# Will this change to a Trainium2 kernel pass its check?

The kernel runs 3 model parts in a row (falcon, hunyuan, whisper) on the 8 cores of one Trainium2 chip. It is written with Tile and Bass and kept as a source tree under src/, which a build step joins into one file. The check builds it, runs it in the instruction-level simulator with the race detector on, and compares the outputs with a reference. The source before the change passes.

## The change

~~~diff
--- a/src/common/exchange.py
+++ b/src/common/exchange.py
@@ -1,4 +1,6 @@
-from src.common.types import GROUPS
+from concourse.replica_groups import get_hbm_peer
+from src.common.types import ENG, GROUPS
+SLOTS = 128
 class Exchange:
     def __init__(self, env):
         self.env, self.tc = env, env.tc
@@ -13,4 +15,16 @@
         self.run([(out, in_, {"repeat": pattern})], stream)
     def all_to_all(self, out, in_, pattern="R p S f -> S p R f", stream=None):
         self.run([(out, in_, {"rearrange": pattern})], stream)
+    def swap_pair(self, moves, stream=None):
+        outs = [out for out, _ in moves]
+        with self.tc.collective(replica_groups=GROUPS, shared_outs=outs, sems=1, stream=stream) as cc:
+            engines = set()
+            for arm in self.tc.SwitchCoreId([ENG.Pool], n=SLOTS):
+                peer = get_hbm_peer(arm.pa)
+                for out, in_ in moves:
+                    cc.remote_dma(out, in_, remote_sem=cc.sems[0], pid=peer.peer_pid, routing_id=peer.peer_routing_id,
+                                  dma_engine_mask=peer.peer_dma_mask)
+                engines.add(peer.peer_dma_mask.bit_count())
+            cc.wait_inc(cc.sems[0], engines.pop() * len(moves), acquire=outs)
+            assert not engines
 
--- a/src/falcon/stages.py
+++ b/src/falcon/stages.py
@@ -18,17 +18,19 @@
         env, plan, ins = self.env, self.plan, self.env.ins
         span = plan.rest.again()
         n1 = Norm1(env, span)
-        xs = [n1.fetch(i) for i in range(2)]
-        env.stream.pump("f_wk1")
-        xs.append(n1.fetch(2))
-        env.stream.pump("f_wv1")
-        xs += [n1.fetch(i) for i in range(3, 5)]
         cols = self.cols = columns(env, "f_vec", [
             ("g_a", ins["falcon_g_a"], 128), ("b_a", ins["falcon_b_a"], 128), ("b_q", ins["falcon_b_q"], 128),
             ("b_k", ins["falcon_b_k"], 128), ("b_up", ins["falcon_b_up"], 128)], plan.small, span, 7)
         cols["b_q8"] = env.tile("f_bq8", [128, 2], F32, plan.small)[:]
         env.nc.vector.tensor_scalar_mul(cols["b_q8"], cols["b_q"], qkv.SCALE)
+        xs = [n1.fetch(0)]
+        env.stream.pump("f_wq0")
+        xs.append(n1.fetch(1))
+        env.stream.pump("f_wk1")
+        xs.append(n1.fetch(2))
         bv = row(env, "f_bv", ins["falcon_b_v"], plan.small)
+        env.stream.pump("f_wv1")
+        xs += [n1.fetch(i) for i in range(3, 5)]
         constant_rows(env, plan, span.sub(10 * 1024 + 128))
         h_at = [span.take(KD * 256 * 2) for _ in range(2)]
         for g, (i0, n) in enumerate(GROUPS):
--- a/src/hunyuan/ffn.py
+++ b/src/hunyuan/ffn.py
@@ -3,8 +3,8 @@
 from src.common.types import ALU, BF, F32
 from src.hunyuan.config import CHUNKS, D, KD, MH
 class Part:
-    def __init__(self, env, name, n, x, gate, y, stream):
-        self.env, self.name, self.n, self.x, self.gate, self.y, self.stream = env, name, n, x, gate, y, stream
+    def __init__(self, env, name, n, x, gate, y):
+        self.env, self.name, self.n, self.x, self.gate, self.y = env, name, n, x, gate, y
     def gather(self, h_t, first, span):
         env = self.env
         self.bytes = span.sub(9 * KD * self.n * 2 + 64)
@@ -12,7 +12,7 @@
         mine = env.tile(self.name + "_mine", [128, KD, self.n], BF, span)
         self.h = env.tile(self.name + "_hall", [128, 8, KD, self.n], BF, span)
         env.nc.gpsimd.tensor_copy(mine[:], h_t[:, :, first:first + self.n])
-        env.exchange.gather(self.h[:].rearrange("p r k t -> p r (k t)"), mine[:].rearrange("p k t -> p (k t)"), stream=self.stream)
+        env.exchange.gather(self.h[:].rearrange("p r k t -> p r (k t)"), mine[:].rearrange("p k t -> p (k t)"))
     def up(self, bias, groups, span, banks):
         env, n = self.env, 8 // groups
         w = env.stream.take("h_wup")
@@ -23,7 +23,7 @@
             hid = self.hid[:, :, n * g * self.n:n * (g + 1) * self.n]
             ffn.up(env, lambda k, m: w[:, k, 128 * m:128 * m + 128], KD, MH, self.h, cores, hid, bias, banks)
             self.pieces.append((hid, lambda send, j, cores=cores: send[:, cores, j, :], lambda ps: ps.rearrange("p (r t) -> p r t", t=self.n)))
-    def down(self, bias, chunks, span, banks, sum_banks):
+    def down(self, bias, chunks, span, banks, sum_banks, stream=None):
         env, n = self.env, self.n
         size, slots = max(c for _, c in chunks) * n * 8 * 2, self.bytes.again() if len(chunks) > 1 else span
         at = [slots.take(size) for _ in range(4 if len(chunks) > 1 else 2)]
@@ -35,7 +35,7 @@
             env.nc.vector.tensor_tensor(t, ps, self.gate[0:n, c], ALU.mult)
             env.nc.vector.tensor_tensor(self.y[:, c], t, self.x[0:n, c], ALU.add)
         for m0, count in chunks:
-            sums.run(self.pieces, m0, count, slice(0, n), close, banks, sum_banks, self.stream)
+            sums.run(self.pieces, m0, count, slice(0, n), close, banks, sum_banks, stream)
 ALL_CHUNKS = ((0, D // 128),)
 assert NEXT + MORE == 96 and CHUNKS
 
--- a/src/hunyuan/stages.py
+++ b/src/hunyuan/stages.py
@@ -105,24 +105,26 @@
         norm_turn(env, self.h_t, self.x1[:], EPS, self.mod[4], self.mod[3], temp, "h_n3", (6, 7))
         self.x_more = env.tile("h_x_more", [MORE, D], F32, span)
         env.nc.gpsimd.dma_start(out=self.x_more[:], in_=self.x1[NEXT:OWN, :])
-    def feed_forward(self, part, first, groups, chunks, span, banks, sum_banks):
-        part.gather(self.h_t, first, span)
-        part.up(self.b_up, groups, span, banks)
-        part.down(self.b_down, chunks, span, banks, sum_banks)
     def feed_next(self, y, span, banks, sum_banks):
         self.y_next = y
-        self.feed_forward(Part(self.env, "h_next", NEXT, self.x1, self.gates[1], y, None), 0, 1, ALL_CHUNKS, span, banks, sum_banks)
+        part = Part(self.env, "h_next", NEXT, self.x1, self.gates[1], y)
+        part.gather(self.h_t, 0, span)
+        part.up(self.b_up, 1, span, banks)
+        part.down(self.b_down, ALL_CHUNKS, span, banks, sum_banks)
     def feed_more(self, span, banks, sum_banks, stream):
         self.y_more = self.env.tile("h_y_more", [MORE, D], BF, span)
-        part = Part(self.env, "h_more", MORE, self.x_more, self.gates[1], self.y_more, stream)
-        self.feed_forward(part, NEXT, 2, CHUNKS, span, banks, sum_banks)
+        part = Part(self.env, "h_more", MORE, self.x_more, self.gates[1], self.y_more)
+        part.gather(self.h_t, NEXT, span)
+        part.up(self.b_up, 2, span, banks)
+        part.down(self.b_down, CHUNKS, span, banks, sum_banks, stream)
         self.env.stream.done("h_wup", *[f"h_wdn{m}" for m in range(0, MH, 2)])
-    def store(self, stream=None):
+    def collect(self, stream):
         env = self.env
-        every = env.nc.dram_tensor("hunyuan_every", [8, OWN, D], BF, addr_space="Shared")
-        env.exchange.run([(every[:, 0:NEXT, :], self.y_next[:], {"repeat": "R p f -> S R p f"}),
-                          (every[:, NEXT:OWN, :], self.y_more[:], {"repeat": "R p f -> S R p f"})], stream)
+        self.every = env.nc.dram_tensor("hunyuan_every", [8, OWN, D], BF, addr_space="Shared")
+        env.exchange.run([(self.every[:, 0:NEXT, :], self.y_next[:], {"repeat": "R p f -> S R p f"}),
+                          (self.every[:, NEXT:OWN, :], self.y_more[:], {"repeat": "R p f -> S R p f"})], stream)
+    def store(self):
         for block in BLOCKS[0:2]:
-            dst, src = rows_in_order(every, *block, D)(env.outs[1])
-            env.nc.sync.dma_start(out=dst, in_=src)
+            dst, src = rows_in_order(self.every, *block, D)(self.env.outs[1])
+            self.env.nc.sync.dma_start(out=dst, in_=src)
 
--- a/src/schedule.py
+++ b/src/schedule.py
@@ -14,8 +14,8 @@
 from src.whisper import plan as whisper_plan
 from src.whisper.config import D as WD, T as WT
 from src.whisper.stages import Whisper
-SBUF = 191 * 1024
-CONST, HAND, KEEP, RING = 2560, 4096, 27 * 1024, 62 * 1024
+SBUF = 212736
+CONST, HAND, KEEP, RING = 2560, 5632, 27 * 1024, 62 * 1024
 def run(tc, ins, outs):
     pools = tc.sbuf_pool(name="sbuf", bufs=1), tc.psum_pool(name="psum", bufs=1)
     with pools[0] as sbuf, pools[1] as psum, tc.manual_schedule(engines={ENG.SP}):
@@ -29,7 +29,7 @@
         work = span.sub(span.left, "work")
         env.stream.plan(falcon_plan.qkv_loads(ins) + falcon_plan.out_loads(ins))
         env.stream.plan(falcon_plan.ffn_loads(ins) + hunyuan_plan.loads(ins))
-        env.stream.plan(whisper_plan.loads_before(ins) + whisper_plan.loads(ins))
+        env.stream.plan(whisper_plan.loads(ins))
         falcon, hunyuan = Falcon(env, work.again()), Hunyuan(env, keep)
         falcon.projections()
         falcon.attention(hunyuan.fetch)
@@ -40,26 +40,23 @@
         falcon.up()
         falcon.down_first(hand_over.again())
         hunyuan.attention_input(falcon.y[0:OWN, 0:D], Span(work.end - 12 * 1024, 12 * 1024), free.again())
-        falcon.down_later((0, 1, 2, 3), (4, 5), "late")
+        falcon.down_later((0, 1, 2, 3), (4, 5), None)
+        tail = Span(work.end - 8 * 1024, 8 * 1024)
         hunyuan.attention(Span(free.end, work.end - 12 * 1024 - free.end))
+        whisper = Whisper(env, Span(work.start, free.end - work.start))
+        whisper.fetch(falcon.plan.att.end - 8 * 1024, tail.start)
+        spot = Span(hunyuan.work.end - 12 * 1024, 12 * 1024)
+        whisper.before(spot, (6, 7))
+        hunyuan.cross_attention()
+        hunyuan.norm3(hunyuan.work.again(), falcon.plan.att.end - 8 * 1024)
         falcon.store()
-        hunyuan.cross_attention()
-        hunyuan.norm3(hunyuan.work.again(), free.again())
-        span = Span(hunyuan.work.start + 11 * 1024, hunyuan.work.end - hunyuan.work.start - 11 * 1024)
-        hunyuan.feed_next(env.tile("h_y_next", [NEXT, D], BF, hand_over.again()), free.again(), (0, 1, 2), (3, 4, 5))
-        hunyuan.feed_more(span.again(), (0, 1, 2), (3, 4), "late")
-        hunyuan.store("late")
-        late = work.again()
-        x = whisper_input(env, hunyuan.y_next, late)
-        whisper = Whisper(env, late.sub(26 * 1024))
-        whisper.before(late.again_from(), (0, 1, 2, 3, 4, 5))
-        whisper.run(x, late)
-def whisper_input(env, y, span):
-    mine = env.nc.dram_tensor("whisper_mine", [NEXT, WD], BF)
-    every = env.nc.dram_tensor("whisper_every", [8, NEXT, WD], BF)
-    env.nc.sync.dma_start(out=mine[:, :], in_=y[:, 0:WD])
-    env.exchange.gather(every[:, :, :], mine[:, :], "R p f -> S R p f")
-    x = env.tile("w_x", [WT, WD], BF, span)
-    env.nc.sync.dma_start(out=x[:], in_=every[:, :, :].rearrange("r t c -> (r t) c"))
-    return x
+        parts = Span(hunyuan.work.start + 11 * 1024, 40 * 1024)
+        hunyuan.feed_next(env.tile("h_y_next", [NEXT, D], BF, hand_over.start), parts.sub(10752), (0, 1, 2), (3, 4, 5))
+        x = env.tile("w_x", [WT, WD], BF, hand_over.start + D * 2)
+        env.exchange.gather(x[:], hunyuan.y_next[:, 0:WD], "R p f -> S (R p) f")
+        hunyuan.feed_more(parts, (6, 7), (6, 7), "late")
+        hunyuan.collect("late")
+        late = Span(parts.end, work.end - parts.end)
+        whisper.run(x, Span(hunyuan.keep.start, 8192 + 5760), late)
+        hunyuan.store()
 
--- a/src/whisper/config.py
+++ b/src/whisper/config.py
@@ -4,6 +4,7 @@
 KD, MH = D // 128, HID // 8 // 128
 MEM = 1536
 R_TILES = MEM // 128
+HALF = MEM // 2
 EPS = 1e-5
 SCALE = 0.125
 N4 = D // 4
--- a/src/whisper/cross_kv.py
+++ b/src/whisper/cross_kv.py
@@ -1,34 +1,35 @@
 from src.common.turn import turn_all
 from src.common.types import BF, F32
 from src.common.vectors import add_row, row
-from src.whisper.config import CHUNKS, D, E, G, HEADS, KD, MEM, R_TILES
-def run(env, b_ck, k_t, v, temp, banks):
+from src.whisper.config import CHUNKS, D, E, G, HALF, HEADS, KD, R_TILES
+def inputs(env, temp):
+    return row(env, "w_bcv", env.ins["whisper_b_cv"], temp)
+def run(env, b_cv, b_ck, k_t, v, temp, banks):
     nc, ins = env.nc, env.ins
-    b_cv = row(env, "w_bcv", ins["whisper_b_cv"], temp)
-    nc.vector.memset(k_t[E:E + 2, :, :], 1.0)
-    nc.vector.memset(v[:], 1.0)
-    mem_at = [temp.take(D * 2) for _ in range(4)]
-    mem_t = env.tile("w_mem_t", [128, KD, MEM], BF, temp)
+    nc.gpsimd.memset(k_t[E:E + 2, :, :], 1.0)
+    nc.gpsimd.memset(v[:], 1.0)
+    mem_at, mem_t_at = [temp.take(D * 2) for _ in range(2)], [temp.take(D * 2) for _ in range(2)]
     w_ck, w_cv = env.stream.take("w_wck"), env.stream.take("w_wcv")
-    for j in range(R_TILES):
-        m = env.tile("w_mem", [128, D], BF, mem_at[j % 4])
+    for j in range(R_TILES // 2):
+        m = env.tile("w_mem", [128, D], BF, mem_at[j % 2])
+        mem_t = env.tile("w_mem_t", [128, KD, 128], BF, mem_t_at[j % 2])
         env.stream.load(m[:], ins["whisper_mem"][128 * j:128 * j + 128, :])
-        cols = slice(128 * j, 128 * j + 128)
-        turn_all(env, mem_t[:, :, cols], m, 128, 128, KD, banks[0:2])
-        ps = env.bank("w_cv_ps", [128, G], F32, banks[2 + j % 2])
+        turn_all(env, mem_t, m, 128, 128, KD, banks[0:1])
+        ps = env.bank("w_cv_ps", [128, G], F32, banks[1])
         add_row(env, ps[:], b_cv[:], 128)
         for k in range(KD):
-            nc.tensor.matmul(ps[:], mem_t[:, k, cols], w_cv[:, k, :], start=False, stop=k == KD - 1)
+            nc.tensor.matmul(ps[:], mem_t[:, k, :], w_cv[:, k, :], start=False, stop=k == KD - 1)
         env.evac.copy(v[:, j, :, 0:E], ps[:].rearrange("p (h e) -> p h e", h=HEADS))
-        if j % 4 < 3:
-            continue
-        cols = slice(128 * (j - 3), 128 * (j + 1))
+        cols = slice(128 * j, 128 * j + 128)
         for c, (at, width) in enumerate(CHUNKS):
-            ps = env.bank("w_ck_ps", [128, 512], F32, banks[4 + c % 2])
+            ps = env.bank("w_ck_ps", [128, 128], F32, banks[c % 2])
             for k in range(KD):
-                nc.tensor.matmul(ps[0:width, :], w_ck[:, k, at:at + width], mem_t[:, k, cols], start=k == 0, stop=k == KD - 1)
+                nc.tensor.matmul(ps[0:width, :], w_ck[:, k, at:at + width], mem_t[:, k, :], start=k == 0, stop=k == KD - 1)
             for i in range(width // E):
                 p = slice(E * i, E * i + E)
                 env.evac.affine(k_t[0:E, at // E + i, cols], ps[p, :], 1.0, b_ck[p, c:c + 1])
-    env.stream.done("w_wck", "w_wcv")
+    half = R_TILES // 2
+    moves = [(k_t[0:E, i, HALF:], k_t[0:E, i, 0:HALF]) for i in range(HEADS)]
+    moves.append((v[:, half:, :, :].rearrange("p j h e -> p (j h e)"), v[:, 0:half, :, :].rearrange("p j h e -> p (j h e)")))
+    env.exchange.swap_pair(moves, "late")
 
--- a/src/whisper/plan.py
+++ b/src/whisper/plan.py
@@ -4,7 +4,7 @@
 SPEC = {
     **{f"whisper_w_{n}": (None, QUAD) for n in ("q", "k", "v", "cq", "ck", "cv")},
     **{f"whisper_b_{n}": (QUAD,) for n in ("q", "k", "v", "cq", "ck", "cv")},
-    "whisper_w_up": (None, ALL), "whisper_b_up": (ALL,), "whisper_w_down": (ALL, None), "whisper_b_down": (ALL,),
+    "whisper_mem": ("hbm", None), "whisper_w_up": (None, ALL), "whisper_b_up": (ALL,), "whisper_w_down": (ALL, None), "whisper_b_down": (ALL,),
 }
 def loads_before(ins):
     return [rows(f"w_w{n}", ins[f"whisper_w_{n}"], 0, KD) for n in ("ck", "cv")]
--- a/src/whisper/stages.py
+++ b/src/whisper/stages.py
@@ -1,13 +1,16 @@
 from src.common.norms import norm_turn
 from src.common.types import BF, F32
 from src.common.vectors import columns, row, rows_of
-from src.whisper import cross, cross_kv, ffn, self_attn, wide
+from src.whisper import cross, cross_kv, ffn, plan, self_attn, wide
 from src.whisper.config import D, E, EPS, G, HEADS, K_AUG, KD, MEM, R_TILES, SCALE, T, V_W
 class Whisper:
     def __init__(self, env, keep):
         self.env, self.keep = env, keep
         self.k_t = env.tile("w_ck_t", [128, HEADS, MEM], BF, keep)
         self.v = env.tile("w_cv", [128, R_TILES, HEADS, V_W], BF, keep)
+    def fetch(self, k_at, v_at):
+        for load, at in zip(plan.loads_before(self.env.ins), (k_at, v_at)):
+            self.env.stream.side(load, at)
     def before(self, temp, banks):
         env, ins = self.env, self.env.ins
         vec = [(n, ins[f"whisper_{n}"], 128) for n in ("g_a", "b_a", "g_c", "b_c", "g_m", "b_m")]
@@ -18,43 +21,42 @@
         one = columns(env, "w_bck1", [("b", cb[256:G], 64)], self.keep, temp, banks[0])["b"]
         env.nc.vector.tensor_copy(b_ck[:, 0:2], two)
         env.nc.vector.tensor_copy(b_ck[:, 2:3], one)
-        cross_kv.run(env, b_ck[:], self.k_t, self.v, temp, banks)
-    def run(self, x, work):
+        cross_kv.run(env, cross_kv.inputs(env, temp), b_ck[:], self.k_t, self.v, temp, banks)
+    def run(self, x, keep, span):
         env, ins, nc, cols = self.env, self.env.ins, self.env.nc, self.cols
-        x1, x2 = (env.tile(n, [T, D], F32, work) for n in ("w_x1", "w_x2"))
-        span = work.sub(work.left)
-        rest = span.again()
-        bias = rows_of(env, "w_bqkv", [ins[f"whisper_b_{n}"] for n in "qkv"], rest)
-        b_o, b_cq, b_co, b_up, b_down = (row(env, f"w_b{n}", ins[f"whisper_b_{n}"], rest) for n in ("o", "cq", "co", "up", "down"))
-        q_t, k_t = (env.tile(n, [128, HEADS, T], BF, rest) for n in ("w_q", "w_k"))
-        v = env.tile("w_v", [T, HEADS, V_W], BF, rest)
-        mix = env.tile("w_mix", [T, HEADS, E], BF, rest)
-        h = env.tile("w_h", [128, KD, T], BF, rest)
-        nc.vector.memset(v[:], 1.0)
-        temp = rest.sub(rest.left)
-        norm_turn(env, h, x, EPS, cols["g_a"], cols["b_a"], temp.again(), "w_n", (6, 7))
+        x1 = env.tile("w_x1", [T, D], F32, keep)
+        b_cq, b_up, b_down = (row(env, f"w_b{n}", ins[f"whisper_b_{n}"], keep) for n in ("cq", "up", "down"))
+        bias = rows_of(env, "w_bqkv", [ins[f"whisper_b_{n}"] for n in "qkv"], span)
+        b_o, b_co = (row(env, f"w_b{n}", ins[f"whisper_b_{n}"], span) for n in ("o", "co"))
+        q_t, k_t = (env.tile(n, [128, HEADS, T], BF, keep) for n in ("w_q", "w_k"))
+        v = env.tile("w_v", [T, HEADS, V_W], BF, keep)
+        mix = env.tile("w_mix", [T, HEADS, E], BF, keep)
+        h = env.tile("w_h", [128, KD, T], BF, keep)
+        nc.gpsimd.memset(v[:], 1.0)
+        temp = span.sub(span.left)
+        norm_turn(env, h, x, EPS, cols["g_a"], cols["b_a"], temp.again(), "w_n", (4, 5))
         ps = self_attn.project(env, h, env.stream.take("w_wqkv"), bias, 3, (0, 1, 2))
         env.stream.done("w_wqkv")
         t = temp.again()
         self_attn.to_rows(env, q_t, ps[0], SCALE, t, 3)
         self_attn.to_rows(env, k_t, ps[1], 1.0, t, 4)
         env.evac.copy(v[:, :, 0:E], ps[2][:].rearrange("p (h e) -> p h e", h=HEADS))
-        self_attn.attend(env, q_t, k_t, v, mix, t, (5, 6, 7))
+        self_attn.attend(env, q_t, k_t, v, mix, t, (5, 3, 4))
         t = temp.again()
         wide.project(env, "o", wide.gather_mix(env, mix, t, 4), b_o, x, x1, (0, 1, 2, 3))
-        norm_turn(env, h, x1[:], EPS, cols["g_c"], cols["b_c"], temp.again(), "w_n", (6, 7))
+        norm_turn(env, h, x1[:], EPS, cols["g_c"], cols["b_c"], temp.again(), "w_n", (4, 5))
         t = temp.again()
         q_t = env.tile("w_cq", [128, HEADS, T], BF, t)
         ps = self_attn.project(env, h, env.stream.take("w_wcq"), b_cq, 1, (0,))
         env.stream.done("w_wcq")
         self_attn.to_rows(env, q_t, ps[0], SCALE, t, 4)
-        cross.attend(env, q_t, self.k_t, self.v, mix, t, 1, 4, (5, 6), 7)
+        cross.attend(env, q_t, self.k_t, self.v, mix, t, 1, 4, (0, 4), 5)
         t = temp.again()
-        wide.project(env, "co", wide.gather_mix(env, mix, t, 4), b_co, x1, x2, (0, 1, 2, 3))
-        norm_turn(env, h, x2[:], EPS, cols["g_m"], cols["b_m"], temp.again(), "w_n", (6, 7))
+        wide.project(env, "co", wide.gather_mix(env, mix, t, 4), b_co, x1, x1, (0, 1, 2, 3))
+        norm_turn(env, h, x1[:], EPS, cols["g_m"], cols["b_m"], temp.again(), "w_n", (4, 5))
         t = temp.again()
         y = env.tile("w_y", [T, D], BF, t)
-        ffn.run(env, h, b_up, b_down, x2, y, t, (0, 1, 2, 3))
+        ffn.run(env, h, b_up, b_down, x1, y, t, (0, 1, 2, 3))
         env.nc.sync.dma_start(out=env.outs[2][:, :], in_=y[:])
         assert K_AUG == E + 2
 
~~~

## Review

The diff moves spans, reuses h_y_next's neighbourhood and adds swap_pair. Where does src/schedule.py place free, hand_over, keep, work and the late stream, and in which order do the stages run around the changed hunk?

~~~text
$ cat -n src/schedule.py | sed -n '1,66p'
1	from src.common.arena import Arena, Span
2	from src.common.consts import Consts
3	from src.common.env import Env
4	from src.common.evac import Evac
5	from src.common.exchange import Exchange
6	from src.common.owners import NEXT
7	from src.common.stream import Stream
8	from src.common.types import BF, ENG
9	from src.falcon import plan as falcon_plan
10	from src.falcon.stages import Falcon
11	from src.hunyuan import plan as hunyuan_plan
12	from src.hunyuan.config import D, OWN
13	from src.hunyuan.stages import Hunyuan
14	from src.whisper import plan as whisper_plan
15	from src.whisper.config import D as WD, T as WT
16	from src.whisper.stages import Whisper
17	SBUF = 191 * 1024
18	CONST, HAND, KEEP, RING = 2560, 4096, 27 * 1024, 62 * 1024
19	def run(tc, ins, outs):
20	    pools = tc.sbuf_pool(name="sbuf", bufs=1), tc.psum_pool(name="psum", bufs=1)
21	    with pools[0] as sbuf, pools[1] as psum, tc.manual_schedule(engines={ENG.SP}):
22	        env = Env(tc, ins, outs, Arena(sbuf, psum))
23	        span = Span(0, SBUF, "sbuf")
24	        env.consts = Consts(env, span.sub(CONST, "constants"))
25	        env.exchange, env.evac = Exchange(env), Evac(env)
26	        env.stream = Stream(env, span.sub(RING, "ring"))
27	        hand_over = span.sub(HAND, "hand-over")
28	        keep = span.sub(KEEP, "what does not depend on the layer before")
29	        work = span.sub(span.left, "work")
30	        env.stream.plan(falcon_plan.qkv_loads(ins) + falcon_plan.out_loads(ins))
31	        env.stream.plan(falcon_plan.ffn_loads(ins) + hunyuan_plan.loads(ins))
32	        env.stream.plan(whisper_plan.loads_before(ins) + whisper_plan.loads(ins))
33	        falcon, hunyuan = Falcon(env, work.again()), Hunyuan(env, keep)
34	        falcon.projections()
35	        falcon.attention(hunyuan.fetch)
36	        falcon.output()
37	        falcon.send()
38	        free = Span(falcon.plan.att.start, 16896)
39	        hunyuan.before(free.again(), (6, 7))
40	        falcon.up()
41	        falcon.down_first(hand_over.again())
42	        hunyuan.attention_input(falcon.y[0:OWN, 0:D], Span(work.end - 12 * 1024, 12 * 1024), free.again())
43	        falcon.down_later((0, 1, 2, 3), (4, 5), "late")
44	        hunyuan.attention(Span(free.end, work.end - 12 * 1024 - free.end))
45	        falcon.store()
46	        hunyuan.cross_attention()
47	        hunyuan.norm3(hunyuan.work.again(), free.again())
48	        span = Span(hunyuan.work.start + 11 * 1024, hunyuan.work.end - hunyuan.work.start - 11 * 1024)
49	        hunyuan.feed_next(env.tile("h_y_next", [NEXT, D], BF, hand_over.again()), free.again(), (0, 1, 2), (3, 4, 5))
50	        hunyuan.feed_more(span.again(), (0, 1, 2), (3, 4), "late")
51	        hunyuan.store("late")
52	        late = work.again()
53	        x = whisper_input(env, hunyuan.y_next, late)
54	        whisper = Whisper(env, late.sub(26 * 1024))
55	        whisper.before(late.again_from(), (0, 1, 2, 3, 4, 5))
56	        whisper.run(x, late)
57	def whisper_input(env, y, span):
58	    mine = env.nc.dram_tensor("whisper_mine", [NEXT, WD], BF)
59	    every = env.nc.dram_tensor("whisper_every", [8, NEXT, WD], BF)
60	    env.nc.sync.dma_start(out=mine[:, :], in_=y[:, 0:WD])
61	    env.exchange.gather(every[:, :, :], mine[:, :], "R p f -> S R p f")
62	    x = env.tile("w_x", [WT, WD], BF, span)
63	    env.nc.sync.dma_start(out=x[:], in_=every[:, :, :].rearrange("r t c -> (r t) c"))
64	    return x
~~~

The order of stages and spans is printed: CONST 2560, RING 63488, then hand-over, keep and work, with the late stream in down_later. The names falcon.plan.att.end, hunyuan.keep and hunyuan.work come from Hunyuan and Falcon. Which tiles does Hunyuan put in keep and work (diff hunk on src/hunyuan/stages.py)?

~~~text
$ cat -n src/hunyuan/stages.py | sed -n '1,80p'
1	from src.common.arena import Span
2	from src.common.norms import norm_turn
3	from src.common.owners import BLOCKS, MORE, NEXT, rows_in_order
4	from src.common.turn import turn_all
5	from src.common.types import ALU, BF, F32
6	from src.common.vectors import add_row, columns, row, rows_of
7	from src.hunyuan import cross, cross_kv, modulate, plan, qkv
8	from src.hunyuan.config import CHUNKS, D, E, EPS, HEADS, K_AUG, KD, MEM, MH, MINE, N4, OWN, ROOT, SCALE, T, TILES, V_W
9	from src.hunyuan.ffn import ALL_CHUNKS, Part
10	from src.hunyuan.self_attn import SelfAttention
11	class Hunyuan:
12	    def __init__(self, env, keep):
13	        self.env, self.small = env, keep.sub(1024)
14	        self.keep = keep.sub(keep.left)
15	    def fetch(self, temp):
16	        env, ins = self.env, self.env.ins
17	        w_mod, w_ckv = plan.loads_before(ins)
18	        env.stream.side(w_ckv, temp)
19	        self.text = cross_kv.inputs(env, temp)
20	        self.cond = modulate.inputs(env, temp)
21	        env.stream.side(w_mod, self.keep.start)
22	    def before(self, temp, banks):
23	        env, ins, keep = self.env, self.env.ins, self.keep
24	        span = temp.again()
25	        g = columns(env, "h_gain", [(n, ins[f"hunyuan_g_{n}"], E) for n in ("qn", "kn", "cqn", "ckn")], self.small, span, banks[0])
26	        for n in g:
27	            env.nc.vector.tensor_scalar_mul(g[n], g[n], ROOT * (SCALE if "q" in n else 1.0))
28	        self.gain = {n: v[0:E, :] for n, v in g.items()}
29	        self.b_up = columns(env, "h_bup", [("b", ins["hunyuan_b_up"], 128)], self.small, span, banks[0])["b"]
30	        every = modulate.compute(env, *self.cond, span, banks)
31	        self.k_all = env.tile("h_k_all", [E, 8, MINE, MEM], BF, keep)
32	        self.v_all = env.tile("h_v_all", [128, 8, 2, MINE, V_W], BF, keep)
33	        self.mod, self.gates = modulate.fetch(env, every, keep, span, banks[0])
34	        cross_kv.run(env, *self.text, self.gain["ckn"], self.k_all, self.v_all, temp.again(), banks)
35	    def attention_input(self, x, temp, span):
36	        env, ins = self.env, self.env.ins
37	        self.x = x
38	        self.rows = rows_of(env, "h_bqkv", [ins[f"hunyuan_b_{n}"] for n in "qkv"], temp), row(env, "h_bo", ins["hunyuan_b_o"], temp)
39	        mine = env.tile("h_ht", [128, KD, OWN], BF, temp)
40	        self.h = env.tile("h_hall", [128, KD, T], BF, span)
41	        norm_turn(env, mine, x, EPS, self.mod[1], self.mod[0], temp, "h_n1", (6, 7))
42	        env.exchange.gather(self.h[:].rearrange("p k (r t) -> p k r t", t=OWN), mine[:], "R p k t -> S p k R t")
43	        env.stream.hold(self.h[:])
44	    def attention(self, work):
45	        env, ins, nc, x, h = self.env, self.env.ins, self.env.nc, self.x, self.h
46	        span = work.again()
47	        bias, b_o = self.rows
48	        q, k = (env.tile(n, [128, MINE, T], BF, span) for n in ("h_q", "h_k"))
49	        v = env.tile("h_v", [128, TILES, MINE, V_W], BF, span)
50	        nc.gpsimd.memset(q[64:128, :, :], 0.0)
51	        nc.gpsimd.memset(k[64:96, :, :], 0.0)
52	        nc.gpsimd.memset(k[96:K_AUG, :, :], 1.0)
53	        nc.gpsimd.memset(v[:, :, :, E:V_W], 1.0)
54	        temps = [span.sub(4096) for _ in range(2)]
55	        mix = env.tile("h_mix", [E, 8, MINE, OWN], BF, span)
56	        all_mix = env.tile("h_all_mix", [E, 8, MINE, OWN], BF, span)
57	        att = SelfAttention(env, q, k, v, span)
58	        self.x1 = env.tile("h_x1", [OWN, D], F32, work.end - D * 4)
59	        self.work = Span(work.start, work.end - D * 4 - work.start)
60	        for i in range(TILES):
61	            qkv.project(env, i, h, bias, (self.gain["qn"], self.gain["kn"]), q, k, v, temps[i % 2].again(), (2 * (i % 2), 2 * (i % 2) + 1), (4, 5))
62	        env.stream.done("h_wqkv")
63	        for head in range(MINE):
64	            att.row_max(head, (0, 2), 6)
65	        for head in range(MINE):
66	            att.head(head, (0, 2), (4, 5))
67	            att.turn(head, mix[:, :, head, :], 7)
68	        flat = "p r h t -> p r (h t)"
69	        env.exchange.all_to_all(all_mix[:].rearrange(flat), mix[:].rearrange(flat))
70	        ps = [env.bank("h_y_ps", [OWN, N4], F32, b) for b in range(4)]
71	        for n in range(4):
72	            add_row(env, ps[n][:], b_o[:, N4 * n:N4 * n + N4], OWN)
73	        for r in range(8):
74	            w = env.stream.take(f"h_wo{r}")
75	            for i in range(MINE):
76	                for n in range(4):
77	                    nc.tensor.matmul(ps[n][:], all_mix[:, r, i, :], w[:, i, N4 * n:N4 * n + N4], start=False, stop=r == 7 and i == 1)
78	            env.stream.done(f"h_wo{r}")
79	        for n in range(4):
80	            c = slice(N4 * n, N4 * n + N4)
~~~

hunyuan.work is passed to norm3 at src/schedule.py line 47. What do cross_attention, norm3 and the feed methods of src/hunyuan/stages.py take from their spans?

~~~text
$ cat -n src/hunyuan/stages.py | sed -n '81,130p'
81	            nc.vector.tensor_tensor(self.x1[:, c], ps[n][:], self.gates[0][:, c], ALU.mult)
82	            nc.vector.tensor_tensor(self.x1[:, c], self.x1[:, c], x[:, c], ALU.add)
83	    def cross_attention(self):
84	        env, ins, nc = self.env, self.env.ins, self.env.nc
85	        span = self.work.again()
86	        b_cq, b_co = (row(env, f"h_b{n}", ins[f"hunyuan_b_{n}"], span) for n in ("cq", "co"))
87	        xb = env.tile("h_xb", [OWN, D], BF, span)
88	        x_t, mix_t = (env.tile(n, [128, KD, OWN], BF, span) for n in ("h_xt", "h_mixt"))
89	        q_t = env.tile("h_cq", [128, HEADS, OWN], BF, span)
90	        mix = env.tile("h_cmix", [OWN, HEADS, E], BF, span)
91	        nc.scalar.copy(xb[:], self.x1[:])
92	        turn_all(env, x_t, xb, OWN, 128, KD, (6, 7))
93	        cross.queries(env, x_t, b_cq, self.gain["cqn"], q_t, span.sub(12 * 1024), (0, 1, 2, 3), (6, 7))
94	        cross.attend(env, q_t, self.k_all, self.v_all, mix, span, (0, 2), (6, 7), (4, 5))
95	        turn_all(env, mix_t, mix[:].rearrange("p h e -> p (h e)"), OWN, 128, KD, (6, 7))
96	        names = [f"h_wco{k}" for k in range(KD)]
97	        ps = cross.dense(env, mix_t, lambda k: env.stream.take(names[k])[:, 0, :], b_co, (0, 1, 2, 3), names)
98	        for n in range(4):
99	            c = slice(N4 * n, N4 * n + N4)
100	            nc.vector.tensor_tensor(self.x1[:, c], ps[n][:], self.x1[:, c], ALU.add)
101	    def norm3(self, span, temp):
102	        env = self.env
103	        self.b_down = row(env, "h_bdn", self.env.ins["hunyuan_b_down"], span)
104	        self.h_t = env.tile("h_h3t", [128, KD, OWN], BF, span)
105	        norm_turn(env, self.h_t, self.x1[:], EPS, self.mod[4], self.mod[3], temp, "h_n3", (6, 7))
106	        self.x_more = env.tile("h_x_more", [MORE, D], F32, span)
107	        env.nc.gpsimd.dma_start(out=self.x_more[:], in_=self.x1[NEXT:OWN, :])
108	    def feed_forward(self, part, first, groups, chunks, span, banks, sum_banks):
109	        part.gather(self.h_t, first, span)
110	        part.up(self.b_up, groups, span, banks)
111	        part.down(self.b_down, chunks, span, banks, sum_banks)
112	    def feed_next(self, y, span, banks, sum_banks):
113	        self.y_next = y
114	        self.feed_forward(Part(self.env, "h_next", NEXT, self.x1, self.gates[1], y, None), 0, 1, ALL_CHUNKS, span, banks, sum_banks)
115	    def feed_more(self, span, banks, sum_banks, stream):
116	        self.y_more = self.env.tile("h_y_more", [MORE, D], BF, span)
117	        part = Part(self.env, "h_more", MORE, self.x_more, self.gates[1], self.y_more, stream)
118	        self.feed_forward(part, NEXT, 2, CHUNKS, span, banks, sum_banks)
119	        self.env.stream.done("h_wup", *[f"h_wdn{m}" for m in range(0, MH, 2)])
120	    def store(self, stream=None):
121	        env = self.env
122	        every = env.nc.dram_tensor("hunyuan_every", [8, OWN, D], BF, addr_space="Shared")
123	        env.exchange.run([(every[:, 0:NEXT, :], self.y_next[:], {"repeat": "R p f -> S R p f"}),
124	                          (every[:, NEXT:OWN, :], self.y_more[:], {"repeat": "R p f -> S R p f"})], stream)
125	        for block in BLOCKS[0:2]:
126	            dst, src = rows_in_order(every, *block, D)(env.outs[1])
127	            env.nc.sync.dma_start(out=dst, in_=src)
~~~

The lines show h_x1 at work.end - D * 4 inside the attention span, row b_o in the last 12 KiB, and norm3 with its temp passed to norm_turn. The diff passes bare integers (fetch, norm3, h_y_next, w_x) to env.tile. What does src/common/arena.py do with an integer place, and how does it order a new tile against the previous holders of its bytes?

~~~text
$ cat -n src/common/arena.py | sed -n '1,80p'
1	from math import prod
2	from src.common.types import size_of
3	ALIGN = 32
4	BANK = 2048
5	def bytes_of(shape, dtype):
6	    return prod(shape[1:]) * size_of(dtype)
7	class Span:
8	    def __init__(self, start, size, name="span"):
9	        self.start, self.end, self.at, self.name = start, start + size, start, name
10	    def take(self, size):
11	        at = self.at
12	        self.at += -(-size // ALIGN) * ALIGN
13	        assert self.at <= self.end, f"{self.name}: {self.at - self.end} bytes too many"
14	        return at
15	    def sub(self, size, name=None):
16	        return Span(self.take(size), size, name or self.name)
17	    def again(self):
18	        return Span(self.start, self.end - self.start, self.name)
19	    def again_from(self):
20	        return Span(self.at, self.end - self.at, self.name)
21	    @property
22	    def left(self):
23	        return self.end - self.at
24	class Arena:
25	    def __init__(self, sbuf, psum):
26	        self.sbuf, self.psum = sbuf, psum
27	    def tile(self, name, shape, dtype, at):
28	        if isinstance(at, Span):
29	            at = at.take(bytes_of(shape, dtype))
30	        return self.sbuf.tile(list(shape), dtype, name=name, offset=at)
31	    def bank(self, name, shape, dtype, bank):
32	        return self.psum.tile(list(shape), dtype, name=name, offset=bank * BANK)
~~~

Integer places and whisper.fetch lead to stream.side. Where in src/ are stream and norm_turn defined?

~~~text
$ grep -rnE '^class |^    def |^def |^[A-Z_, 0-9]+ = ' src
src/main.py:5:def input_shard_spec():
src/main.py:7:def tile_stack_falcon_hunyuan_whisper_kernel(tc, ins, outs):
src/hunyuan/stages.py:11:class Hunyuan:
src/hunyuan/stages.py:12:    def __init__(self, env, keep):
src/hunyuan/stages.py:15:    def fetch(self, temp):
src/hunyuan/stages.py:22:    def before(self, temp, banks):
src/hunyuan/stages.py:35:    def attention_input(self, x, temp, span):
src/hunyuan/stages.py:44:    def attention(self, work):
src/hunyuan/stages.py:83:    def cross_attention(self):
src/hunyuan/stages.py:101:    def norm3(self, span, temp):
src/hunyuan/stages.py:108:    def feed_forward(self, part, first, groups, chunks, span, banks, sum_banks):
src/hunyuan/stages.py:112:    def feed_next(self, y, span, banks, sum_banks):
src/hunyuan/stages.py:115:    def feed_more(self, span, banks, sum_banks, stream):
src/hunyuan/stages.py:120:    def store(self, stream=None):
src/hunyuan/cross_kv.py:6:def inputs(env, temp):
src/hunyuan/cross_kv.py:10:def run(env, mem, bias, gain, k_all, v_all, temp, banks):
src/hunyuan/cross.py:7:def dense(env, x_t, weight, bias, banks, release=()):
src/hunyuan/cross.py:19:def queries(env, x_t, bias, gain, q_t, span, banks, turn_banks):
src/hunyuan/cross.py:25:def attend(env, q_t, k_all, v_all, mix, span, score_banks, turn_banks, out_banks):
src/hunyuan/config.py:2:T, D, HID = 768, 1408, 6144
src/hunyuan/config.py:3:OWN, TILES = OWN2, 6
src/hunyuan/config.py:4:HEADS, E = 16, 88
src/hunyuan/config.py:5:MINE = 2
src/hunyuan/config.py:6:KD, MH = D // 128, HID // 8 // 128
src/hunyuan/config.py:7:MEM, MEM_D = 256, 1024
src/hunyuan/config.py:8:KM = MEM_D // 128
src/hunyuan/config.py:9:EPS = 1e-6
src/hunyuan/config.py:10:SCALE = 0.106600358
src/hunyuan/config.py:11:ROOT = float(E) ** 0.5
src/hunyuan/config.py:12:N4 = D // 4
src/hunyuan/config.py:13:CHUNKS = ((0, 3), (3, 3), (6, 3), (9, 2))
src/hunyuan/config.py:14:K_AUG = 98
src/hunyuan/config.py:15:V_W = E + 2
src/hunyuan/modulate.py:4:WIDTH = 6 * D // 8
src/hunyuan/modulate.py:5:PART = WIDTH // 3
src/hunyuan/modulate.py:6:def inputs(env, temp):
src/hunyuan/modulate.py:10:def compute(env, cond, bias, temp, banks):
src/hunyuan/modulate.py:35:def fetch(env, every, span, temp, bank):
src/hunyuan/plan.py:4:SPEC = {
src/hunyuan/plan.py:10:def loads_before(ins):
(254 lines in all)
~~~

src/common/arena.py lines 27 to 30 use an integer as a fixed offset with no cursor, so two tiles taken from one integer share their place; ordering against older tiles is left to the pool. The 40 lines shown did not reach the stream or norms. What does norm_turn in src/common/norms.py, called by norm3 with the new integer temp, allocate from it?

~~~text
$ grep -rnE . src/common/norms.py
1:from concourse import mybir
2:from src.common.types import ALU, AX, BF, F32
3:def inv_sqrt(env, out, in_, eps, span, name):
4:    nc, shape = env.nc, list(in_.shape)
5:    v, a = env.tile(name + "_v", shape, F32, span), env.tile(name + "_a", shape, F32, span)
6:    nc.vector.tensor_scalar_add(v[:], in_, eps)
7:    bits = a[:].bitcast(mybir.dt.int32)
8:    nc.vector.tensor_scalar(bits, v[:].bitcast(mybir.dt.int32), 1, None, ALU.logical_shift_right)
9:    nc.vector.tensor_scalar(out.bitcast(mybir.dt.int32), bits, -1.0, float(0x5F3759DF), ALU.mult, ALU.add)
10:    for _ in range(3):
11:        nc.vector.tensor_tensor(a[:], out, out, ALU.mult)
12:        nc.vector.scalar_tensor_tensor(a[:], a[:], -0.5, v[:], ALU.mult, ALU.mult)
13:        nc.vector.scalar_tensor_tensor(out, a[:], 1.5, out, ALU.add, ALU.mult)
14:def row_stats(env, x, eps, span, name):
15:    nc, (p, width) = env.nc, x.shape
16:    parts = next(n for n in range(-(-width // 512), 9) if width % n == 0)
17:    step = width // parts
18:    stats = env.tile(name + "_st", [p, parts, 6], F32, span)
19:    mv = env.tile(name + "_mv", [p, 2], F32, span)
20:    for c in range(parts):
21:        nc.vector.bn_stats(stats[:, c, :], x[:, c * step:(c + 1) * step])
22:    nc.vector.bn_aggr(mv[:], stats[:])
23:    inv = env.tile(name + "_inv", [p, 1], F32, span)
24:    inv_sqrt(env, inv[:], mv[:, 1:2], eps, span, name)
25:    return mv[:, 0:1], inv[:]
26:def normalize(env, out, x, mean, inv):
27:    env.nc.vector.tensor_scalar(out, x, mean, inv, ALU.subtract, ALU.mult)
28:def head_norm(env, out, xs, heads, width, eps, span, name):
29:    nc, p, every = env.nc, xs[0].shape[0], heads * len(xs)
30:    sq = env.tile(name + "_sq", [p, every, width], F32, span)
31:    total, inv = (env.tile(name + n, [p, every], F32, span) for n in ("_sum", "_inv"))
32:    views = [x.rearrange("p (h e) -> p h e", h=heads) for x in xs]
33:    for j, x in enumerate(views):
34:        nc.scalar.square(sq[:, heads * j:heads * j + heads, :], x)
35:    nc.vector.reduce_sum(total[:], sq[:], axis=AX.X)
36:    inv_sqrt(env, inv[:], total[:], width * eps, span, name)
37:    for j, x in enumerate(views):
38:        h = slice(heads * j, heads * j + heads)
39:        nc.vector.tensor_tensor(out[:, h, :], x, inv[:, h].unsqueeze(2).broadcast_to([p, heads, width]), ALU.mult)
40:def norm_turn(env, out, x, eps, scale, shift, span, name, banks):
(53 lines in all)
~~~

What do side, load, pump, hold, take and done do in src/common/stream.py, imported at src/schedule.py line 7, and which engine issues the loads?

~~~text
$ cat -n src/common/stream.py | sed -n '1,80p'
1	from src.common.arena import bytes_of
2	from src.common.types import BF
3	class Load:
4	    def __init__(self, name, shape, parts):
5	        self.name, self.shape, self.parts = name, list(shape), parts
6	        self.bytes = -(-bytes_of(self.shape, BF) // 32) * 32
7	def rows(name, w, first, count, p=128):
8	    cols = w.shape[1]
9	    src = w[first:first + count * p, :].rearrange("(k p) c -> p k c", p=p)
10	    return Load(name, [p, count, cols], [(lambda t: t[:], src)])
11	def side_by_side(name, ws, chunks):
12	    widths = [w.shape[1] for w in ws]
13	    parts, at = [], 0
14	    for w, n in zip(ws, widths):
15	        parts.append((lambda t, at=at, n=n: t[:, :, at:at + n], w[:, :].rearrange("(k p) c -> p k c", p=128)))
16	        at += n
17	    return Load(name, [128, chunks, at], parts)
18	class Stream:
19	    def __init__(self, env, span):
20	        self.env, self.start, self.end = env, span.start, span.end
21	        self.queue, self.live, self.tiles, self.freed = [], [], {}, set()
22	        self.at = self.start
23	    def plan(self, loads):
24	        self.queue += loads
25	    def _room(self, size):
26	        if not self.live:
27	            return self.start if self.at + size > self.end else self.at
28	        tail = self.live[0][1]
29	        if self.at > tail:
30	            if self.at + size <= self.end:
31	                return self.at
32	            return self.start if self.start + size <= tail else None
33	        return self.at if self.at + size <= tail else None
34	    def pump(self, last=None):
35	        while self.queue and last not in self.tiles:
36	            load = self.queue[0]
37	            at = self._room(load.bytes)
38	            if at is None:
39	                return
40	            self.queue.pop(0)
41	            tile = self.env.tile(load.name, load.shape, BF, at)
42	            for dst, src in load.parts:
43	                self.load(dst(tile), src)
44	            self.live.append((load.name, at, load.bytes))
45	            self.tiles[load.name] = tile
46	            self.at = at + load.bytes
47	    def load(self, tile, src):
48	        self.env.nc.sync.dma_start(out=tile, in_=src)
49	    def side(self, load, at):
50	        tile = self.env.tile(load.name, load.shape, BF, at)
51	        for dst, src in load.parts:
52	            self.load(dst(tile), src)
53	        self.tiles[load.name] = tile
54	    def hold(self, *aps):
55	        sp = self.env.nc.sync
56	        sp.keepalive_nop([sp.lower_ap(ap) for ap in aps])
57	    def take(self, name):
58	        assert name in self.tiles, f"{name} has no room yet; ring holds {[e[0] for e in self.live]}"
59	        return self.tiles[name]
60	    def done(self, *names):
61	        self.freed |= set(names)
62	        while self.live and self.live[0][0] in self.freed:
63	            self.live.pop(0)
64	        self.pump()
~~~

The diff moves falcon.store behind whisper.before and uses falcon.plan.att.end - 8 * 1024 as the place of w_wck. Where do the tiles of src/falcon/stages.py lie?

~~~text
$ cat -n src/falcon/stages.py | sed -n '1,80p'
1	from src.common.arena import Span
2	from src.common.owners import BLOCKS, rows_in_order
3	from src.common.types import BF, F32
4	from src.common.vectors import columns, row, spread
5	from src.falcon import ffn, mix, qkv
6	from src.falcon.alibi import constant_rows
7	from src.falcon.attend import Attend
8	from src.falcon.config import D, E, HEADS, KD, MH, PIECE, T, TILES
9	from src.falcon.norm1 import Norm1
10	from src.falcon.norm2 import Norm2
11	from src.falcon.plan import Plan
12	from src.falcon.scores import RowMax
13	GROUPS = ((0, 1), (1, 1), (2, 2), (4, 2), (6, 2))
14	class Falcon:
15	    def __init__(self, env, work):
16	        self.env, self.plan = env, Plan(env, work)
17	    def projections(self):
18	        env, plan, ins = self.env, self.plan, self.env.ins
19	        span = plan.rest.again()
20	        n1 = Norm1(env, span)
21	        xs = [n1.fetch(i) for i in range(2)]
22	        env.stream.pump("f_wk1")
23	        xs.append(n1.fetch(2))
24	        env.stream.pump("f_wv1")
25	        xs += [n1.fetch(i) for i in range(3, 5)]
26	        cols = self.cols = columns(env, "f_vec", [
27	            ("g_a", ins["falcon_g_a"], 128), ("b_a", ins["falcon_b_a"], 128), ("b_q", ins["falcon_b_q"], 128),
28	            ("b_k", ins["falcon_b_k"], 128), ("b_up", ins["falcon_b_up"], 128)], plan.small, span, 7)
29	        cols["b_q8"] = env.tile("f_bq8", [128, 2], F32, plan.small)[:]
30	        env.nc.vector.tensor_scalar_mul(cols["b_q8"], cols["b_q"], qkv.SCALE)
31	        bv = row(env, "f_bv", ins["falcon_b_v"], plan.small)
32	        constant_rows(env, plan, span.sub(10 * 1024 + 128))
33	        h_at = [span.take(KD * 256 * 2) for _ in range(2)]
34	        for g, (i0, n) in enumerate(GROUPS):
35	            h = env.tile("f_h", [128, KD, 128 * n], BF, h_at[g % 2])
36	            for i in range(i0, i0 + n):
37	                n1.run(i, xs[i], cols, h, 128 * (i - i0), (0, 1))
38	                if i + 5 < TILES:
39	                    xs.append(n1.fetch(i + 5))
40	                elif i + 5 == TILES:
41	                    env.stream.pump()
42	            qkv.project(env, plan, cols, bv, h, 128 * i0, 128 * n, (2, 3, 4, 5, 6))
43	        env.stream.done(*[f"f_w{w}{part}" for part in range(2) for w in "qkv"])
44	    def attention(self, before_mix):
45	        env, plan, ins = self.env, self.plan, self.env.ins
46	        span = plan.rest.again()
47	        self.all_mix = env.tile("f_all_mix", [128, 2, 8, 128], BF, span)
48	        mixes = [env.tile("f_mix", [128, 8, 128], BF, span) for _ in range(2)]
49	        top, att = RowMax(env, plan, span), Attend(env, plan, span)
50	        self.own = env.tile("f_own", [128, D], BF, span)
51	        mix.fetch_own(env, ins["falcon_x"], self.own)
52	        self.gain, self.bias = spread(env, "f_gm", ins["falcon_g_m"], 128, span), spread(env, "f_bm", ins["falcon_b_m"], 128, span)
53	        self.b_o = row(env, "f_bo", ins["falcon_b_o"], plan.small)
54	        self.b_down = row(env, "f_bdn", ins["falcon_b_down"], plan.small)
55	        before_mix(Span(plan.rest.start + 48 * 1024, plan.rest.end - plan.rest.start - 48 * 1024))
56	        top.run(0, (0, 1, 2), 7)
57	        for head in range(HEADS):
58	            pair = head // 2
59	            if head + 1 < HEADS:
60	                top.run(head + 1, (0, 1, 2), 7)
61	            if head % 2 == 0:
62	                rows = env.tile("f_rows", [128, TILES, 2 * E], BF, att.rows_at[pair])
63	            att.head(head, rows, (3, 4), (5, 6))
64	            if head % 2:
65	                att.turn(rows, mixes[pair][:], 7)
66	                env.exchange.all_to_all(self.all_mix[:, pair, :, :], mixes[pair][:])
67	        env.stream.hold(self.all_mix[:, 1, :, :])
68	    def output(self):
69	        env, plan = self.env, self.plan
70	        self.x1 = env.tile("f_x1", [128, D], F32, plan.att.end - D * 4)
71	        self.norm = Norm2(env, self.own, self.x1, self.gain, self.bias, plan.small, plan.rest.start + 4096)
72	        mix.project(env, self.all_mix, self.b_o, self.norm, (0, 1, 2, 3))
73	        self.norm.finish()
74	    def send(self):
75	        env = self.env
76	        span = self.plan.rest.again()
77	        self.hid_x = env.tile("f_hidx", [128, MH, 512], BF, span)
78	        self.hid_y = env.tile("f_hidy", [128, MH, 256], BF, span)
79	        self.hid_b = env.tile("f_hidb", [128, MH, 256], BF, span)
80	        self.slots = span.again_from()
~~~

Norms: row_stats takes three small tiles from its span and inv_sqrt two more, so an integer span would stack them, but the tail of norm_turn is unprinted. Stream: side loads go on nc.sync with no ring slot, and done frees only ring entries. f_x1 lies at att.end - D * 4. Where do falcon.y and the later falcon tiles lie, and what does store read?

~~~text
$ cat -n src/falcon/stages.py | sed -n '80,140p'
80	        self.slots = span.again_from()
81	        self.alls = [env.tile("f_h2all", [128, 8, KD, PIECE], BF, span) for _ in range(4)]
82	        mine = Span(self.plan.att.start + 12 * 1024, 4096)
83	        for q in range(4):
84	            self.norm.send(q, self.alls[q], mine, 4 + q % 2)
85	            if q % 2 == 0:
86	                env.stream.hold(self.alls[q][:])
87	    def up(self):
88	        env = self.env
89	        for h, hid in zip(self.alls, (self.hid_x[:, :, 0:256], self.hid_x[:, :, 256:512], self.hid_y, self.hid_b)):
90	            ffn.up(env, self.cols, h, hid, (0, 1, 2, 3))
91	        env.stream.done(*[f"f_wup{k}" for k in range(0, KD, 4)])
92	    def down_first(self, hand_over):
93	        env = self.env
94	        self.y = env.tile("f_y", [128, D], BF, hand_over)
95	        at = [self.slots.take(ffn.SLOT) for _ in range(ffn.SENDS + ffn.RECVS)]
96	        self.down = ffn.Down(env, self.b_down, self.x1, self.y, self.hid_x, self.hid_y, self.hid_b, at[:ffn.SENDS], at[ffn.SENDS:])
97	        self.down.first((0, 1, 2, 3, 4), (5, 6))
98	    def down_later(self, banks, sum_banks, stream):
99	        env = self.env
100	        self.down.later(banks, sum_banks, stream)
101	        env.stream.done(*[f"f_wdn{m}" for m in range(0, MH, 2)])
102	        self.every = env.nc.dram_tensor("falcon_every", [8, 128, D], BF, addr_space="Shared")
103	        env.exchange.gather(self.every[:, :, :], self.y[:], "R p f -> S R p f", stream)
104	    def store(self):
105	        for block in BLOCKS:
106	            dst, src = rows_in_order(self.every, *block, D)(self.env.outs[0])
107	            self.env.nc.sync.dma_start(out=dst, in_=src)
~~~

norm_turn was cut at line 40 in the earlier listing of src/common/norms.py, and norm3 now hands it the integer att.end - 8 * 1024. Does norm_turn pass its span on to row_stats, where several tiles would share one offset, or turn it into a Span first?

~~~text
$ cat -n src/common/norms.py | sed -n '40,53p'
40	def norm_turn(env, out, x, eps, scale, shift, span, name, banks):
41	    nc, (n, d) = env.nc, x.shape
42	    mean, inv = row_stats(env, x, eps, span, name)
43	    xn = env.tile(name + "_xn", [n, d], BF, span)
44	    normalize(env, xn[:], x, mean, inv)
45	    per = 1024 // n
46	    for i, k0 in enumerate(range(0, d // 128, per)):
47	        count = min(per, d // 128 - k0)
48	        ps = env.bank("turn_ps", [128, count, n], BF, banks[i % len(banks)])
49	        for k in range(count):
50	            nc.tensor.transpose(ps[:, k, :], xn[:, 128 * (k0 + k):128 * (k0 + k) + 128], env.consts.ident[0:n, 0:n])
51	        for k in range(count):
52	            c = slice(k0 + k, k0 + k + 1)
53	            env.evac.affine(out[:, k0 + k, :], ps[:, k, :], scale[:, c], shift[:, c])
~~~

The stages use plan.att, plan.rest and plan.small as places, and none of their sizes are printed. Which offsets and sizes do the Plan class and the load lists of src/falcon/plan.py give them?

~~~text
$ grep -rnE . src/falcon/plan.py
1:from src.common.stream import rows
2:from src.common.types import ALL, BF
3:from src.falcon.config import HEADS, KD, MH, T, TILES, V_W
4:SPEC = {
5:    "falcon_w_q": (None, ALL), "falcon_w_k": (None, ALL), "falcon_w_v": (None, ALL),
6:    "falcon_b_q": (ALL,), "falcon_b_k": (ALL,), "falcon_b_v": (ALL,), "falcon_slope": (ALL,),
7:    "falcon_w_up": (None, ALL), "falcon_b_up": (ALL,), "falcon_w_down": (ALL, None),
8:}
9:def qkv_loads(ins):
10:    return [rows(f"f_w{w}{part}", ins[f"falcon_w_{w}"], part * 1024, 8) for w in "qkv" for part in range(2)]
11:def out_loads(ins):
12:    return [rows(f"f_wo{p}{r}", ins["falcon_w_o"], 256 * r + 128 * p, 1) for p in range(2) for r in range(8)]
13:def ffn_loads(ins):
14:    up = [rows(f"f_wup{k}", ins["falcon_w_up"], 128 * k, 4) for k in range(0, KD, 4)]
15:    return up + [rows(f"f_wdn{m}", ins["falcon_w_down"], 128 * m, 2) for m in range(0, MH, 2)]
16:class Plan:
17:    def __init__(self, env, work):
18:        self.small = work.sub(10 * 1024, "falcon small")
19:        self.att = work.sub(25088, "falcon att")
20:        self.rest = work.sub(work.left, "falcon rest")
21:        att = self.att.again()
22:        self.q = env.tile("f_q", [128, HEADS, T], BF, att)
23:        self.k = env.tile("f_k", [128, HEADS, T], BF, att)
24:        self.v = env.tile("f_v", [128, TILES, HEADS, V_W], BF, att)
~~~

norm_turn passes its span straight to row_stats, which allocates h_n3_st and h_n3_mv before bn_stats writes the first; with an integer they share one offset, and bn_aggr reads one and writes the other. att is 25088 bytes. What do the pages in docs/ say of tiles that overlap by manual offset, and of deadlock?

~~~text
$ grep -rnE '[Dd]eadlock|[Oo]verlap.*(tile|offset)|(tile|offset).*[Oo]verlap|offset=|[Rr]eleased? .*(tile|slot)' docs
(library or docs, not printed)
~~~

The Tile page, docs/trainium-docs/programming-models/02-tile.md line 62, answers the question: if a single instruction has one tile as its input and a different tile that shares bytes with it as its output, the build ends with a deadlock report. This matches bn_aggr at src/common/norms.py line 22 under the integer temp. Does the check report a deadlock, and does it name these tiles?

## Verdict

1. The change gives norm3 the integer falcon.plan.att.end - 8 * 1024 as temp; before, src/schedule.py line 47 gave free.again(), a Span. The diff leaves norm3's body alone, and src/hunyuan/stages.py line 105 passes temp to norm_turn.
2. Before, Arena.tile (src/common/arena.py lines 27-30) advanced the Span for each tile, so the temporaries had separate bytes. An integer goes straight to offset=, with no cursor.
3. norm_turn passes it to row_stats (src/common/norms.py line 42), so h_n3_st, h_n3_mv, h_n3_inv, h_n3_v, h_n3_a and h_n3_xn likely all start at that offset. env.tile itself was not opened; that it reaches Arena.tile unchanged is likely.
4. bn_aggr (line 22) reads h_n3_st and writes h_n3_mv on the same bytes. The write has to wait for the older tile's users, which include bn_aggr itself. Tile refuses such an instruction as a deadlock. Lines 6, 8 and 44 repeat the pattern. This hazard likely fires and weighs most.
5. Still open, for want of lines: the semaphore count and peers of swap_pair; the late stream's order against gather; the life of h_x1 and the Whisper tiles in late; banks 4 to 7; nc.sync order of the side loads and the moved stores. falcon.store reads DRAM falcon_every (src/falcon/stages.py lines 104-107), so SBUF reuse does not touch its source.
6. The cycle in step 4 should stop the build before any of them could show in a run.

Forecast: deadlock.

## The check

~~~text
tile_stack_falcon_hunyuan_whisper.py: 43 modules, 1528 lines
E   concourse.bass_interp.DeadlockException: Deadlock detected!
E   Tile h_n3_st_6054 (needed by I-6056, InstBNStats from src/common/norms.py:21) is waiting for a slot of tag 'offset=126464 bytes=96 bufs=1 align_bytes=32' of pool 'sbuf' (bufs=1); live tiles on the bytes of that tag's free slots: h_bdn_6051.
E   Tile w_wo10_6864 (needed by I-6865, InstDMACopy from src/common/stream.py:48) is waiting for a slot of tag 'offset=29440 bytes=2560 bufs=1 align_bytes=32' of pool 'sbuf' (bufs=1); live tiles on the bytes of that tag's free slots: h_wup_5767.
E   If tiles on the same bytes must be live at the same time, give one of them other bytes, for example with offset= or a larger ring window.
Core 0 deadlocked waiting for tile slot h_n3_st_6054 (space=SB, bytes=12288, tag=Some("offset=126464 bytes=96 bufs=1 align_bytes=32_sbuf_95")) in I-6056
Core 0 deadlocked waiting for tile slot h_n3_st_6054 (space=SB, bytes=12288, tag=Some("offset=126464 bytes=96 bufs=1 align_bytes=32_sbuf_95")) in I-6057
Core 0 deadlocked waiting for tile slot h_n3_st_6054 (space=SB, bytes=12288, tag=Some("offset=126464 bytes=96 bufs=1 align_bytes=32_sbuf_95")) in I-6058
Core 0 deadlocked waiting for tile slot h_n3_st_6054 (space=SB, bytes=12288, tag=Some("offset=126464 bytes=96 bufs=1 align_bytes=32_sbuf_95")) in I-6059
Core 0 deadlocked waiting for tile slot w_wo10_6864 (space=SB, bytes=327680, tag=Some("offset=29440 bytes=2560 bufs=1 align_bytes=32_sbuf_95")) in I-6865
(cores stuck: [0]; every core's waits and its program are in check.log)
1 failed
~~~

## Finding the cause

The check reports a deadlock at the build and names h_n3_st and h_bdn, with h_n3_mv absent: the integer temp also lands on norm3's own span. The offsets are now computable from printed lines. Does a separate Span behind the 11 KiB that norm3 keeps clear both that clash and the stacking of temporaries?

The message names h_n3_st at offset 126464, waiting on h_bdn. Work starts at 2560 + 63488 + 5632 + 27648 = 99328; att follows 10240 bytes of small (src/falcon/plan.py 18-19) and ends at 109568 + 25088 = 134656. The changed norm3 call gives att.end - 8192 = 126464. free.end is 109568 + 16896 = 126464 too, and hunyuan.work starts there (src/hunyuan/stages.py 59). Norm3 puts h_bdn there first and this row of b_down stays needed until the feed's down calls, so the later h_n3_st never gets its bytes. The same integer would also stack h_n3_st, h_n3_mv and h_n3_xn, since src/common/arena.py 27-30 moves no cursor. The w_wo10 wait on h_wup is likely a consequence: h_wup is freed after feed_more.

~~~diff
--- a/src/schedule.py
+++ b/src/schedule.py
@@ -48,7 +48,7 @@
         spot = Span(hunyuan.work.end - 12 * 1024, 12 * 1024)
         whisper.before(spot, (6, 7))
         hunyuan.cross_attention()
-        hunyuan.norm3(hunyuan.work.again(), falcon.plan.att.end - 8 * 1024)
+        hunyuan.norm3(hunyuan.work.again(), Span(hunyuan.work.start + 11 * 1024, 4096))
         falcon.store()
         parts = Span(hunyuan.work.start + 11 * 1024, 40 * 1024)
         hunyuan.feed_next(env.tile("h_y_next", [NEXT, D], BF, hand_over.start), parts.sub(10752), (0, 1, 2), (3, 4, 5))
~~~

The build likely gets past h_n3_st, and the w_wo10 wait likely goes with it. The temporaries lie from 137728, behind h_bdn, h_h3t and h_x_more and below h_x1 at 194816. The check likely passes; swap_pair's count remains unproven.

~~~text
tile_stack_falcon_hunyuan_whisper.py: 43 modules, 1528 lines
Relative error of output 0 in the simulator: 4.651e-03
Relative error of output 1 in the simulator: 5.015e-03
Relative error of output 2 in the simulator: 6.527e-03
1 passed
~~~

## Why

The changed src/schedule.py gave norm3 the integer 126464 as temp. hunyuan.work starts there too, and norm3 puts h_bdn first in it. In the written order the feed calls hand that row to part.down after part.gather has read norm3's output h_h3t; in feed_more the matmul that reads the row writes sum_ps on bank 6, which waits for norm3's turn_ps on that bank, so that use comes after the norm. The build deadlocked: h_n3_st, at offset 126464, waited for bytes on which h_bdn was live. With a Span from hunyuan.work.start + 11 * 1024 the check passed. That patch also ended the stacking of norm_turn's temporaries, which the runs do not isolate.

The forecast was right, but step 4 put the stop at bn_aggr; the message names the earlier bn_stats and h_bdn.

In these runs the build failed with norm3's temporaries on the bytes of h_bdn, still needed later, and held with their span disjoint from norm3's kept tiles.

Read before the verdict: src/schedule.py:1-66, src/hunyuan/stages.py:1-80, src/hunyuan/stages.py:81-130, src/common/arena.py:1-80, src/common/stream.py:1-80, src/falcon/stages.py:1-80, src/falcon/stages.py:80-140, src/common/norms.py:40-53.
